# Will this change to a Trainium2 kernel pass its check?

The kernel runs 3 model parts in a row (opt350, modernb, gemma1b) on the 8 cores of one Trainium2 chip. It is written with Tile and Bass and kept as a source tree under src/, which a build step joins into one file. The check builds it, runs it in the instruction-level simulator with the race detector on, and compares the outputs with a reference. The source before the change passes.

## The change

~~~diff
--- a/src/common/consts.py
+++ b/src/common/consts.py
@@ -65,6 +65,11 @@
             nc.vector.tensor_copy(out=self.same[m][:], in_=pat[:, i])
             nc.vector.tensor_reduce(out=t[:], in_=self.ident[:].rearrange("p (j r) -> p j r", r=m), axis=AX, op=ALU.add)
             self.range_of[m] = t
+        self.odd = {}
+        for m in (32, 64):
+            n, t = 192 // m, A.small.tile([P, 96], F32, name=f"odd{m}", bufs=1)
+            self.odd[m], source = t, self.same[m][:, :m].rearrange("p (q two) -> p q two", two=2)[:, :, 1]
+            nc.vector.tensor_copy(out=t[:].rearrange("p (n q) -> p n q", n=n), in_=source.unsqueeze(1).to_broadcast([P, n, m // 2]))
         self.folds = A.small.tile([P, P], BF16, name="folds", bufs=1)
         shape = [P, 4, 2, 16]
         ranges = self.range_of[32][:].unsqueeze(2).unsqueeze(3).to_broadcast(shape)
--- a/src/common/tiled.py
+++ b/src/common/tiled.py
@@ -1,4 +1,5 @@
 from src.common.base import ALU, BF16, F32, P
+from src.common.lanes import At
 from src.common.norms import rsqrt
 class Rows:
     def __init__(self, m, D, ranges=None):
@@ -16,7 +17,7 @@
         for j in range(rows.ranges):
             lhsT, rhs = step(j)
             nc.tensor.matmul(out=out[rows.part(j)], lhsT=lhsT, rhs=rhs, start=first and i == 0, stop=last and i == n - 1, tile_position=(0, rows.m * j), skip_group_check=resume)
-def row_stats(ctx, pieces, m, eps, out, then=None):
+def row_stats(ctx, pieces, m, eps, out, then=None, elsewhere=None):
     nc, A = ctx.nc, ctx.arena
     stats = A.work("t_stats", [P, nc.vector.BN_STATS_DIM], F32)
     for rows, data in pieces:
@@ -28,9 +29,22 @@
     yield
     ps = A.bank([P, *shape[1:]])
     nc.tensor.matmul(out=ps[:], lhsT=ctx.consts.same[m][:n], rhs=slots[:n], start=True, stop=True)
+    if elsewhere is not None:
+        q = elsewhere.shape[1]
+        others = A.bank([q, *shape[1:]])
+        nc.tensor.matmul(out=others[:], lhsT=elsewhere[:n], rhs=slots[:n], start=True, stop=True)
     yield
     mv = A.work("t_mv", [P, 2], F32)
     nc.vector.bn_aggr(out=mv[:], in_=ps[:].rearrange("p j s -> p (j s)"))
+    if elsewhere is not None:
+        then(mv[:, 0:1])
+        centered = nc.busy["vector"]
+        of_rows = A.work("t_mv_rows", [P, 2], F32)
+        nc.vector.bn_aggr(out=of_rows[:q], in_=others[:].rearrange("p j s -> p (j s)"))
+        out += [mv[:, 0:1], rsqrt(nc, A, of_rows[:q, 1:2], q, eps)]
+        nc.apart()
+        yield At(centered)
+        return
     out += [mv[:, 0:1], rsqrt(nc, A, mv[:, 1:2], P, eps)]
     if then:
         nc.apart()
--- a/src/modernb/qkv.py
+++ b/src/modernb/qkv.py
@@ -1,6 +1,6 @@
 from src.common.base import ACT, ALU, BF16
 from src.common.lanes import FREE, SENT
-from src.common.tiled import accumulate_tiled, normalize, row_stats, transpose_rows
+from src.common.tiled import accumulate_tiled, row_stats, transpose_rows
 from src.modernb.keys import send_values
 from src.modernb.config import EPS, HH, KC, ROWS
 from src.opt350.config import BLOCKS
@@ -8,10 +8,10 @@
     nc, A, n = ctx.nc, ctx.arena, s.name
     y, hat, hT = A(f"o_y{s.block}"), A(f"m_hat{n}"), A(f"m_hT{n}")
     pieces = [(slice(0, 96), y[:96, :256])] if s.block == 0 else [(slice(0, 64), y[:64, :512]), (slice(64, 128), y[64:128, :256])]
-    width, stats = y.shape[1], []
-    yield from row_stats(ctx, pieces, BLOCKS[s.block].own, EPS, stats)
-    normalize(nc, hat[:, :width], y[:], *stats)
-    yield
+    width, stats, own = y.shape[1], [], BLOCKS[s.block].own
+    center = lambda mean: nc.vector.tensor_scalar(out=hat[:, :width], in0=y[:], scalar1=mean, scalar2=None, op0=ALU.subtract)
+    yield from row_stats(ctx, pieces, own, EPS, stats, center, ctx.consts.odd[own])
+    s.factor = stats[1]
     g = ctx.columns("modernb_g_a")
     if s.own < 32:
         nc.gpsimd.memset(hT[:], 0.0)
@@ -37,10 +37,14 @@
     yield FREE
     v = A(f"m_v{s.name}")
     for j in range(3):
-        nc.scalar.copy(out=v[:, ROWS.cols(j)], in_=ps[32 * j : 32 * j + s.own])
+        rows = slice(32 * j, 32 * j + s.own)
+        nc.scalar.activation(out=v[:, ROWS.cols(j)], in_=ps[rows], func=ACT.Copy, scale=s.factor[rows])
     send_values(ctx, s)
 def qkv(ctx, s):
     yield ctx.stream.need("m_wq", "m_wk", "m_wv")
+    table = ctx.m["rope"][s.name]
+    ctx.nc.vector.tensor_scalar(out=table[:], in0=table[:], scalar1=s.factor, scalar2=None, op0=ALU.mult)
+    yield FREE
     both = slice(0, 2) if s.block == 0 else slice(1, 2)
     yield from heads(ctx, s, both, values(ctx, s))
 def queries(ctx, s):
--- a/src/schedule.py
+++ b/src/schedule.py
@@ -1,4 +1,5 @@
 from contextlib import ExitStack
+from itertools import islice
 from types import SimpleNamespace
 from src.common.arena import Arena
 from src.common.consts import Consts
@@ -74,7 +75,7 @@
         "o_attn1b": lambda: [attend1b()],
         "o_sum0": lambda: [finish.finish(ctx, B0)],
         "o_mix1": lambda: [attend1c(), proj.exchange_mix(ctx, B1)],
-        "m_norm0": lambda: [m_keys.send_fast_rows(ctx), m_qkv.norm(ctx, SET0)],
+        "m_norm0": lambda: [norm_and_rows(ctx)],
         "m_qkv0": lambda: [m_qkv.qkv(ctx, SET0)],
         "m_keys0": lambda: [m_keys.exchange(ctx, SET0)],
         "o_proj1": lambda: [proj.project(ctx, B1)],
@@ -128,6 +129,11 @@
 IDENTITY, START = 0.6, 16.0
 def room():
     yield FREE
+def norm_and_rows(ctx):
+    norm = m_qkv.norm(ctx, SET0)
+    yield from islice(norm, 2)
+    yield from m_keys.send_fast_rows(ctx)
+    yield from norm
 def behind(ctx, stage):
     ctx.stream.sent(stage)
     yield FREE
~~~

## Review

The change moves the rsqrt factor of the norm into the rope table and the value copy, and adds tiles and a second bank. What do the current lines of src/modernb/qkv.py do with hat, hT, the rope table and the values?

~~~text
$ cat -n src/modernb/qkv.py | sed -n '1,80p'
1	from src.common.base import ACT, ALU, BF16
2	from src.common.lanes import FREE, SENT
3	from src.common.tiled import accumulate_tiled, normalize, row_stats, transpose_rows
4	from src.modernb.keys import send_values
5	from src.modernb.config import EPS, HH, KC, ROWS
6	from src.opt350.config import BLOCKS
7	def norm(ctx, s):
8	    nc, A, n = ctx.nc, ctx.arena, s.name
9	    y, hat, hT = A(f"o_y{s.block}"), A(f"m_hat{n}"), A(f"m_hT{n}")
10	    pieces = [(slice(0, 96), y[:96, :256])] if s.block == 0 else [(slice(0, 64), y[:64, :512]), (slice(64, 128), y[64:128, :256])]
11	    width, stats = y.shape[1], []
12	    yield from row_stats(ctx, pieces, BLOCKS[s.block].own, EPS, stats)
13	    normalize(nc, hat[:, :width], y[:], *stats)
14	    yield
15	    g = ctx.columns("modernb_g_a")
16	    if s.own < 32:
17	        nc.gpsimd.memset(hT[:], 0.0)
18	    ps = transpose_rows(ctx, hat[:, :width], width // 128)
19	    yield
20	    if s.block == 0:
21	        odd = ps[:, :, :96].rearrange("p c (j t two) -> p j c t two", j=3, two=2)[:, :, :, :, 1]
22	        gain = g.rearrange("p (j c) -> p j c", c=2).unsqueeze(3).to_broadcast([128, 3, 2, 16])
23	        nc.vector.tensor_tensor(out=hT[:, :, :16].rearrange("p (j c) t -> p j c t", c=2), in0=odd, in1=gain, op=ALU.mult)
24	        yield
25	        return
26	    for j, c in ((0, 4), (1, 2)):
27	        odd = ps[:, :c, 64 * j : 64 * j + 64].rearrange("p c (t two) -> p c t two", two=2)[:, :, :, 1]
28	        k = slice(4 * j, 4 * j + c)
29	        nc.vector.tensor_tensor(out=hT[:, k], in0=odd, in1=g[:, k].unsqueeze(2).to_broadcast([128, c, 32]), op=ALU.mult)
30	    yield
31	def products(ctx, s, out, which):
32	    hT, w = ctx.arena(f"m_hT{s.name}"), ctx.arena(f"m_w{'qkv'[which]}")
33	    accumulate_tiled(ctx.nc, ROWS, out, [lambda j, k=k: (hT[:, k], w[:, k, ROWS.cols(j)]) for k in range(KC)])
34	def values(ctx, s):
35	    nc, A, ps = ctx.nc, ctx.arena, ctx.arena.bank([96, 256])
36	    products(ctx, s, ps[:], 2)
37	    yield FREE
38	    v = A(f"m_v{s.name}")
39	    for j in range(3):
40	        nc.scalar.copy(out=v[:, ROWS.cols(j)], in_=ps[32 * j : 32 * j + s.own])
41	    send_values(ctx, s)
42	def qkv(ctx, s):
43	    yield ctx.stream.need("m_wq", "m_wk", "m_wv")
44	    both = slice(0, 2) if s.block == 0 else slice(1, 2)
45	    yield from heads(ctx, s, both, values(ctx, s))
46	def queries(ctx, s):
47	    yield from heads(ctx, s, slice(0, 1), ())
48	    yield SENT
49	def heads(ctx, s, which, between):
50	    A, n = ctx.arena, which.stop - which.start
51	    bank = A.bank([96, n, 256])
52	    held = s.block == 1 and A.hold(bank)
53	    for i in range(n):
54	        products(ctx, s, bank[:, i], which.start + i)
55	        yield FREE
56	    yield from between
57	    yield from turn(ctx, s, bank, which, held)
58	def turn(ctx, s, bank, which, held):
59	    nc, A, n, W = ctx.nc, ctx.arena, s.name, which.stop - which.start
60	    table = ctx.m["rope"][n]
61	    t, u, out = A(f"m_turn{n}"), A(f"m_cross{n}"), A(f"m_qk{n}")
62	    src = bank[:].rearrange("p w (h two e) -> p (w h) two e", two=2, e=32)
63	    flat = lambda x: x[:, :W].rearrange("p w h two e -> p (w h) two e")
64	    cos = table[:, 0].unsqueeze(1).unsqueeze(1).to_broadcast([96, W * HH, 2, 32])
65	    nc.vector.tensor_tensor(out=flat(t), in0=src, in1=cos, op=ALU.mult)
66	    for half in range(2):
67	        sin = table[:, 1 + half].unsqueeze(1).to_broadcast([96, W * HH, 32])
68	        nc.vector.tensor_tensor(out=flat(u)[:, :, half], in0=src[:, :, 1 - half], in1=sin, op=ALU.mult)
69	    nc.vector.tensor_tensor(out=out[:, :W].rearrange("p w (h two e) -> p (w h) two e", two=2, e=32), in0=flat(t), in1=flat(u), op=ALU.add)
70	    held and A.free(held)
71	    yield
72	    ps = A.bank([64, W, HH, 96], BF16)
73	    for w in range(W):
74	        for h in range(HH):
75	            nc.tensor.transpose(ps[:, w, h], out[:, w, 64 * h : 64 * h + 64], ctx.consts.ident[:96, :96])
76	    yield
77	    own = lambda w: ps[:, w].rearrange("p h (j t) -> p h j t", t=32)[:, :, :, : s.own]
78	    send = A(f"m_send{n}")
79	    if which.start == 0:
80	        qT, rows = A(f"m_qT{n}"), slice(0, 32) if s.block == 0 else slice(32, 64)
~~~

The new odd matrices are built from same[m] in src/common/consts.py. What shape and content does same[m] have, and where are its tiles placed?

~~~text
$ cat -n src/common/consts.py | sed -n '1,80p'
1	from src.common.base import ALU, AX, BF16, F32, MASKED, P
2	from src.common.lanes import FREE
3	class Consts:
4	    def __init__(self, ctx):
5	        self.ctx, self.nc, self.arena = ctx, ctx.nc.real, ctx.arena
6	        self.ident = self.make("ident", [P, P], [[-1, P]])
7	        self.causal = self.arena("causal")
8	        self.nc.gpsimd.memset(self.causal[:], 0.0)
9	        self.select(self.causal[:], [[-1, P]], 0, 1, ALU.is_ge, MASKED)
10	        self.ones = self.arena.small.tile([P, P], BF16, name="ones", bufs=1)
11	        self.nc.gpsimd.memset(self.ones[:], 1.0)
12	        self.first_row, self.rest_rows = self.make("first_row", [3, 64], [[0, 64]]), self.make("rest_rows", [3, 64], [[0, 64]], 1.0, 0.0)
13	        for eps in (1e-5, 1e-6):
14	            self.arena.const(eps)
15	    def select(self, ap, pattern, base, mult, op, fill):
16	        self.nc.gpsimd.affine_select(out=ap, in_=ap, pattern=pattern, compare_op=op, fill=fill, base=base, channel_multiplier=mult)
17	    def make(self, name, shape, pattern, other=0.0, here=1.0):
18	        t = self.arena.small.tile(list(shape), BF16, name=name, bufs=1)
19	        self.nc.gpsimd.memset(t[:], other)
20	        self.select(t[:], pattern, 0, 1, ALU.not_equal, here)
21	        return t
22	    def core_number(self):
23	        self.number = self.arena("core_number")
24	        self.ctx.stream.load("core_number", [(self.number[:], self.nc.partition_id_tensor[:, :].to_broadcast([P, 1]))])
25	    def core_register(self):
26	        self.pid = self.nc.sync.partition_id()
27	        self.ctx.stream.issued += 2.5
28	    def own_gaps(self):
29	        self.gaps = {m: self.arena(f"own_gap{m}") for m in (32, 64)}
30	        for t in self.gaps.values():
31	            m, pattern = t.shape[2], [[P, t.shape[1]], [-1, t.shape[2]]]
32	            self.nc.gpsimd.iota(t[:], pattern=pattern, base=0, channel_multiplier=1, allow_small_or_imprecise_dtypes=True)
33	    def own_rows(self):
34	        A, gpsimd, self.own = self.arena, self.nc.gpsimd, {}
35	        self.core = A("core")
36	        gpsimd.tensor_copy(out=self.core[:], in_=self.number[:])
37	        for n, tiles in ((16, 1), (32, 2), (64, 4)):
38	            gap, at = self.gaps[max(n, 32)], A.small.tile([P, 1], F32, name=f"first_own{n}", bufs=1)
39	            t = self.own[n] = A(f"own{n}")
40	            gpsimd.tensor_scalar(out=at[:], in0=self.core[:], scalar1=float(n), scalar2=None, op0=ALU.mult)
41	            if n < t.shape[2]:
42	                gpsimd.memset(t[:], 0.0)
43	            gpsimd.tensor_scalar(out=t[:, :, :n], in0=gap[:, :tiles, :n], scalar1=at[:], scalar2=None, op0=ALU.is_equal)
44	    def products(self):
45	        nc, A, ident = self.ctx.nc, self.arena, self.ident
46	        rep = {}
47	        for m in (16, 32, 64):
48	            t = rep[m] = A(f"rep{m}")
49	            nc.vector.tensor_copy(out=t[:].rearrange("r (k q) -> r k q", q=m), in_=ident[:m, :m].unsqueeze(1).to_broadcast([m, P // m, m]))
50	        yield FREE
51	        pat = A.bank([P, 2, P], tag="mix")
52	        for i, m in enumerate((32, 64)):
53	            nc.tensor.matmul(out=pat[:, i], lhsT=rep[m][:], rhs=rep[m][:], start=True, stop=True)
54	        one = A.bank([P, 16], tag="turn")
55	        nc.tensor.matmul(out=one[:], lhsT=rep[16][:], rhs=ident[:16, :16], start=True, stop=True)
56	        nc.vector.memset(A("o_qT")[:], 0.0)
57	        self.pat, self.one = pat, one
58	        self.ctx.lanes.warm(4, 0.218)
59	        yield FREE
60	    def more_products(self):
61	        nc, A, pat, one = self.ctx.nc, self.arena, self.pat, self.one
62	        self.same, self.range_of = {}, {}
63	        for i, m in enumerate((32, 64)):
64	            self.same[m], t = A.small.tile([P, P], F32, name=f"same{m}", bufs=1), A.small.tile([P, P // m], F32, name=f"range_of{m}", bufs=1)
65	            nc.vector.tensor_copy(out=self.same[m][:], in_=pat[:, i])
66	            nc.vector.tensor_reduce(out=t[:], in_=self.ident[:].rearrange("p (j r) -> p j r", r=m), axis=AX, op=ALU.add)
67	            self.range_of[m] = t
68	        self.folds = A.small.tile([P, P], BF16, name="folds", bufs=1)
69	        shape = [P, 4, 2, 16]
70	        ranges = self.range_of[32][:].unsqueeze(2).unsqueeze(3).to_broadcast(shape)
71	        nc.vector.tensor_tensor(out=self.folds[:].rearrange("p (j s t) -> p j s t", s=2, t=16), in0=one[:].unsqueeze(1).unsqueeze(1).to_broadcast(shape), in1=ranges, op=ALU.mult)
72	        self.group = A.small.tile([P, 4, 64], BF16, name="group", bufs=1)
73	        nc.vector.memset(self.group[:], 0.0)
74	        for g in range(4):
75	            nc.vector.tensor_copy(out=self.group[:, g, 16 * g : 16 * g + 16], in_=one[:])
76	        yield FREE
~~~

same[m] holds ones where the row indices agree modulo m, so odd[m] picks odd rows. The list of stage m_norm0 goes from two generators to one in src/schedule.py. What does each stage stand beside?

~~~text
$ cat -n src/schedule.py | sed -n '1,80p'
1	from contextlib import ExitStack
2	from types import SimpleNamespace
3	from src.common.arena import Arena
4	from src.common.consts import Consts
5	from src.common.exchange import Exchange
6	from src.common.gelu import COMMON_SET, load_table
7	from src.common.lanes import FLIGHTS, FREE, Lanes, Meter, ordered
8	from src.common.pipeline import Pipeline, Steps
9	from src.common.stream import Stream
10	from src.gemma1b import attention as g_attention
11	from src.gemma1b import ffn as g_ffn
12	from src.gemma1b import finish as g_finish
13	from src.gemma1b import load as g_load
14	from src.gemma1b import plan as g_plan
15	from src.gemma1b import qkv as g_qkv
16	from src.modernb import attention as m_attention
17	from src.modernb import ffn as m_ffn
18	from src.modernb import finish as m_finish
19	from src.modernb import keys as m_keys
20	from src.modernb import load as m_load
21	from src.modernb import plan as m_plan
22	from src.modernb import qkv as m_qkv
23	from src.modernb import tables as m_tables
24	from src.modernb.config import FAST, SET0, SET1
25	from src.opt350 import attention, ffn, finish, load, proj, qkv
26	from src.opt350 import plan as opt_plan
27	from src.opt350.config import BLOCKS
28	B0, B1 = BLOCKS
29	PHASES = [
30	    ("o_load", "", "", ""),
31	    ("", "", "o_qkv0 o_attn0", ""),
32	    ("m_load_a", "o_proj0 o_gather0 o_ffn0", "o_xT1 windows o_qkv1 o_own o_attn1", "ropes"),
33	    ("m_load_f", "o_sum0 m_norm0 m_qkv0 m_keys0", "o_attn1b o_mix1 o_proj1 o_gather1", "g_tables"),
34	    ("g_load_k", "m_attnf", "o_ffn1", ""),
35	    ("", "m_projf m_ffnf g_in", "g_gains m_mask1 switch o_sum1 behind_sum1", "g_keys behind_g_keys"),
36	    ("g_load_w", "g_qkv g_rope", "room", ""),
37	    ("g_load_o", "g_scores g_mix", "m_norm1 m_qkv1", ""),
38	    ("g_load_d", "g_swap o_y0 g_proj", "m_keys1 m_q1", ""),
39	    ("", "g_up g_down g_out", "m_attn0 m_attn1 m_proj1 m_hid1 m_ffn", "m_proj0 m_hid0"),
40	    ("", "", "m_out", ""),
41	]
42	PHASE_OF = {name: i for i, row in enumerate(PHASES) for names in row for name in names.split()}
43	NEEDS = {
44	    "o_proj0": "o_own", "m_norm0": "windows ropes", "g_scores": "g_keys", "switch": "m_keys0",
45	    "g_qkv": "switch g_tables", "m_keys1": "switch", "behind_sum1": "g_in",
46	    "g_swap": "switch", "g_up": "m_qkv1", "m_attn0": "m_keys0", "m_proj0": "m_attn0",
47	    "m_hid0": "m_attn1", "m_hid1": "m_hid0", "m_ffn": "h_of_g_up",
48	}
49	FASTER = {"g_up": "m_attn1", "o_sum0": "o_proj1", "g_rope": "m_keys1"}
50	REQUIRES = {name: f"{NEEDS.get(name, '')} {FASTER.get(name, '')}" for name in {**NEEDS, **FASTER}}
51	TURNS = {"o_ffn0": ("o_attn1b", "o_mix1"), "m_proj0": ("m_attn1",)}
52	BACK = {"o_proj0": -1.0, "m_proj0": 0.1, "m_hid0": 0.1}
53	LOADS = {
54	    "o_x100": "m_wq m_wk m_wv o_g_a1", "o_part0": "m_wgate o_g_m1 o_b_m1", "o_x110": "m_wo g_raw", "m_keys0": "m_wup | m_wdown g_wqkv g_k",
55	    "o_part1": "g_v", "o_sum1": "g_wdown0", "g_keys": "g_wgate", "m_keys1": "| g_wo", "g_mix": "g_wup g_wdown1",
56	}
57	def stages(ctx):
58	    attend1, attend1b, attend1c = attention.in_parts(ctx, B1)
59	    m_attend0, m_attend1 = m_attention.in_parts(ctx)
60	    return {
61	        "o_qkv0": lambda: [ctx.consts.products(), qkv.transpose_x(ctx, B0), ctx.consts.more_products(), qkv.queries_keys(ctx, B0, ctx.columns.turn)],
62	        "o_attn0": lambda: [attention.attend(ctx, B0), proj.exchange_mix(ctx, B0)],
63	        "o_xT1": lambda: [qkv.transpose_x(ctx, B1)],
64	        "o_own": lambda: [proj.own_rows(ctx, b) for b in BLOCKS],
65	        "windows": lambda: [m_tables.windows(ctx)],
66	        "ropes": lambda: [m_tables.ropes(ctx)],
67	        "g_gains": lambda: [g_load.gains(ctx)],
68	        "g_tables": lambda: [g_load.constants(ctx)],
69	        "o_qkv1": lambda: [qkv.queries_keys(ctx, B1)],
70	        "o_proj0": lambda: [proj.project(ctx, B0)],
71	        "o_gather0": lambda: [proj.gather_x1(ctx, B0)],
72	        "o_ffn0": lambda: [ffn.up(ctx, B0), ffn.down(ctx, B0)],
73	        "o_attn1": lambda: [attend1()],
74	        "o_attn1b": lambda: [attend1b()],
75	        "o_sum0": lambda: [finish.finish(ctx, B0)],
76	        "o_mix1": lambda: [attend1c(), proj.exchange_mix(ctx, B1)],
77	        "m_norm0": lambda: [m_keys.send_fast_rows(ctx), m_qkv.norm(ctx, SET0)],
78	        "m_qkv0": lambda: [m_qkv.qkv(ctx, SET0)],
79	        "m_keys0": lambda: [m_keys.exchange(ctx, SET0)],
80	        "o_proj1": lambda: [proj.project(ctx, B1)],
~~~

The hazards to weigh are: the life of s.factor, double scaling of the rope table, its rows, and the PSUM bank order. The factor that qkv later reads is the return value of rsqrt, as the diff shows. Which tile does rsqrt in src/common/norms.py return, and does it accept q rows?

~~~text
$ cat -n src/common/norms.py | sed -n '1,70p'
1	from src.common.base import ACT, F32
2	def rsqrt(nc, arena, src, rows, eps, scale=1.0, n=1):
3	    rstd = arena.work(f"rstd{n}", [128, n], F32)
4	    nc.scalar.activation(out=rstd[:rows], in_=src, func=ACT.Ln, bias=arena.const(eps)[:rows], scale=scale)
5	    nc.scalar.activation(out=rstd[:rows], in_=rstd[:rows], func=ACT.Exp, scale=-0.5)
6	    return rstd[:rows]
~~~

rsqrt returns a slice of work tile rstd1, and src/common/norms.py line 3 names it by n, so users that leave n at 1 ask for the same name. How many slots do work tiles rstd1, t_mv and t_mv_rows get in src/common/arena.py, and how do banks rotate?

~~~text
$ cat -n src/common/arena.py | sed -n '79,158p'
79	    def shares(self, b, q):
80	        at, to = self.offsets[b.name], self.offsets[q.name]
81	        return b is not q and at < to + q.bytes and to < at + b.bytes
82	    def can_make(self, name):
83	        return all(self.bufs[q].dies in self.traced for q in self.before[name])
84	    def can_start(self, stage):
85	        return all(self.can_make(b.name) for b in self.bufs.values() if b.born == stage and b.name not in self.tiles)
86	    def blockers(self, stage):
87	        return {b.name: [q for q in self.before[b.name] if self.bufs[q].dies not in self.traced] for b in self.bufs.values() if b.born == stage and not self.can_make(b.name)}
88	    def open(self, stack):
89	        tc = self.tc
90	        self.pool = stack.enter_context(tc.tile_pool(name="plan", bufs=1))
91	        self.small = stack.enter_context(tc.tile_pool(name="work", bufs=2))
92	        self.banks = stack.enter_context(tc.tile_pool(name="banks", bufs=1, space=bass.MemoryType.PSUM))
93	    def __call__(self, name):
94	        b = self.bufs[name]
95	        lo, hi = self.phase_of[b.born], self.phase_of[b.dies]
96	        assert lo <= self.now <= hi, f"{name} lives in phases {lo}..{hi} ({b.born}..{b.dies}), used in {self.now}"
97	        if name not in self.tiles:
98	            busy = [q for q in self.before[name] if self.bufs[q].dies not in self.traced]
99	            assert not busy, f"{name} lies on bytes of {busy}, which are still in use"
100	            self.tiles[name] = self.pool.tile(list(b.shape), b.dtype, name=name, offset=self.offsets[name])
101	        return self.tiles[name]
102	    def slot(self, name):
103	        n = self.turns[name] = self.turns.get(name, -1) + 1
104	        t = self(name)
105	        return t[:, n % t.shape[1]]
106	    def work(self, name, shape, dtype, bufs=2):
107	        name = f"{name}_{self.lane}"
108	        return self.small.tile(list(shape), dtype, name=name, tag=name, bufs=bufs)
109	    def const(self, value):
110	        if value not in self.consts:
111	            t = self.consts[value] = self.small.tile([128, 1], F32, name=f"const{len(self.consts)}", bufs=1)
112	            self.tc.nc.gpsimd.memset(t[:], value)
113	        return self.consts[value]
114	    def bank(self, shape, dtype=F32, tag="any"):
115	        tag = {
116	            ("fast", "any"): "fast", ("fast", "mix"): "fast", ("fast", "x2"): "turn",
117	            ("main", "any"): "main", ("main", "x2"): "mix", ("side", "any"): "main", ("side", "x2"): "main",
118	        }.get((self.lane, tag), tag)
119	        if tag not in ("main", "borrowed"):
120	            at = {"fast": self.fast_turn, "turn": 6, "mix": 7}[tag]
121	            if tag == "fast":
122	                at = 9 - at if at in self.held else at
123	                assert at not in self.held, "both banks of the fast lane are held"
124	                self.fast_turn, self.bank_count[at] = 9 - at, 1
125	            return self.bank_at(at, shape, dtype)
126	        return self.bank_at(self.take(1), shape, dtype)
127	    def next_bank(self, count=1):
128	        free = [at for at in range(0, MAIN_BANKS, count) if not {at, at + count - 1} & (self.unread | self.held)]
129	        return min(free, key=lambda at: max(map(self.bank_order.index, (at, at + count - 1))), default=None)
130	    def used(self, banks):
131	        self.bank_order = [at for at in self.bank_order if at not in banks] + sorted(banks)
132	    def take(self, count):
133	        at = self.next_bank(count)
134	        assert at is not None, f"no bank is free: {self.unread} are not read yet, {self.held} are held"
135	        self.used({at, at + count - 1})
136	        self.unread |= {at, at + count - 1}
137	        self.bank_count[at] = count
138	        return at
139	    def idle_bank(self, now):
140	        banks = [at for at in (4, 5) if self.fast_rests and at not in self.held] + [self.next_bank()]
141	        at = next((at for at in banks if at is not None and self.quiet[at] <= now), None)
142	        return None if at is None else self.bank_at(at, [128, BANK_F32], F32)
143	    def bank_pair(self):
144	        return self.bank_at(self.take(2), [128, 2 * BANK_F32], F32)
145	    def was_read(self, name, until):
146	        if name.startswith("bank"):
147	            at = int(name[4:].split("_")[0])
148	            banks = {at, at + self.bank_count.get(at, 1) - 1}
149	            for b in banks:
150	                self.quiet[b] = max(self.quiet[b], until)
151	            if at < MAIN_BANKS:
152	                self.unread -= banks
153	                self.used(banks)
154	    def hold(self, tile):
155	        self.held.add(int(tile[:].tensor.name[4:].split("_")[0]))
156	        return tile
157	    def free(self, tile):
158	        self.held.remove(int(tile[:].tensor.name[4:].split("_")[0]))
~~~

The new branch yields At(centered) with a time from nc.busy, and is sliced by islice in src/schedule.py. How do the lanes in src/common/lanes.py treat a yielded At, FREE or a bare yield?

~~~text
$ cat -n src/common/lanes.py | sed -n '80,159p'
80	                self.warm(min(n, WARM_MOST), one)
81	    def lighter(self):
82	        return "vector" if self.busy["vector"] <= self.busy["scalar"] + 0.1 else "scalar"
83	class Lanes:
84	    def __init__(self, ctx):
85	        self.ctx, self.ready = ctx, {"fast": 0.0, "main": 0.0, "side": 0.0}
86	        ctx.nc.warm = self.warm
87	        self.ended = dict(self.ready)
88	    def at_least(self, time):
89	        busy = self.ctx.nc.busy
90	        self.ctx.nc.clock.shift(max(0.0, time - busy["tensor"]))
91	        for clock in (busy, self.ready):
92	            for name in clock:
93	                clock[name] = max(clock[name], time)
94	    def step(self, lane, stages):
95	        meter, arena = self.ctx.nc, self.ctx.arena
96	        name, gen = stages[0]
97	        arena.now, arena.lane = arena.phase_of[name], lane
98	        meter.ready, meter.last = self.ready[lane], None
99	        if lane == "fast":
100	            arena.fast_rests = False
101	        try:
102	            says = next(gen)
103	        except StopIteration:
104	            stages.pop(0)
105	            arena.traced.add(name)
106	            return
107	        if meter.last is not None:
108	            self.ended[lane] = meter.busy[meter.last]
109	        if says == FREE:
110	            return
111	        if isinstance(says, At):
112	            self.ready[lane] = max(self.ready[lane], says.time)
113	            return
114	        end = max(self.ready[lane], self.ended[lane])
115	        if says == SENT:
116	            arena.fast_rests |= lane == "fast"
117	            says = FLIGHTS.get(name, FLIGHT if lane == "fast" else FLIGHT_MAIN)
118	        self.ready[lane] = end + (says or 0.0)
119	    def arrival(self, stage):
120	        meter = self.ctx.nc
121	        return At(max(meter.ready, meter.busy[meter.last]) + FLIGHTS.get(stage, FLIGHT))
122	    def startable(self, stages):
123	        if not stages:
124	            return False
125	        name, gen = stages[0]
126	        arena = self.ctx.arena
127	        if name not in self.started:
128	            if not all(r in arena.traced for r in self.requires.get(name, "").split()) or not arena.can_start(name):
129	                return False
130	            self.started.add(name)
131	        return True
132	    def run(self, todo, requires, turns={}, back={}):
133	        busy = self.ctx.nc.busy
134	        self.requires, self.started, picked = requires, set(), None
135	        while any(todo.values()):
136	            now = max(busy["tensor"], busy["vector"] - LEAD, busy["scalar"] - LEAD)
137	            lanes = [lane for lane in ("fast", "main", "side") if self.startable(todo[lane])]
138	            assert lanes, ("no lane can go on", {stages[0][0]: self.ctx.arena.blockers(stages[0][0]) for stages in todo.values() if stages})
139	            start = {lane: max(self.ready[lane], now if lane != "fast" else 0.0) for lane in lanes}
140	            pick = min(lanes, key=lambda lane: start[lane] + back.get(todo[lane][0][0], BACK[lane]))
141	            mains = todo["main"][0][0] if "main" in lanes else None
142	            if pick == picked == "fast" and mains in turns.get(todo["fast"][0][0], ()):
143	                pick = "main"
144	            elif pick == picked == "main" and "side" in lanes and mains in turns.get(todo["side"][0][0], ()) and self.ready["side"] <= now:
145	                pick = "side"
146	            picked = pick
147	            self.step(pick, todo[pick])
148	    def warm(self, n, one=0.13):
149	        ctx, meter = self.ctx, self.ctx.nc
150	        ps, ones = ctx.arena.idle_bank(meter.busy["tensor"]), ctx.consts.ones[:].unsqueeze(1).to_broadcast([128, 2, 128])
151	        if ps is None:
152	            return
153	        for _ in range(n):
154	            meter.real.tensor.matmul(out=ps[:, :FILL].rearrange("p (k c) -> p k c", k=2), lhsT=ctx.consts.ident[:], rhs=ones, start=True, stop=True)
155	            meter.busy["tensor"] += one
156	            meter.clock.add(meter.busy["tensor"], FILL)
157	def ordered(tc):
158	    E = mybir.EngineType
159	    return tc.manual_schedule(engines={E.PE, E.Activation, E.DVE, E.Pool})
~~~

The rope table is scaled in place by the change, so every writer and reader counts. It is fetched at line 60 of qkv.py, and the ropes stage makes it in src/modernb/tables.py. Are all 96 rows written, and is there one table per set?

~~~text
$ cat -n src/modernb/tables.py | sed -n '1,70p'
1	from src.common.base import ACT, ALU, BF16, F32, MASKED, P
2	from src.common.lanes import FREE
3	from src.common.tiled import accumulate_tiled
4	from src.modernb.config import FAST_KEYS, HH, REACH, ROWS, SETS
5	def load_rope(ctx):
6	    raw = ctx.arena("m_raw")
7	    source = lambda name: ctx.ins[f"modernb_{name}"][:, :].rearrange("(k p) c -> p k c", p=P)
8	    ctx.stream.load("m_raw", [(raw[:, :, n], source(name)) for n, name in enumerate(("cos", "sin"))])
9	def rope(ctx, s):
10	    nc, A, raw, pick = ctx.nc, ctx.arena, ctx.arena("m_raw"), ctx.consts.own[s.own]
11	    ps, first = A.bank([96, 2, 32]), 0 if s.block == 0 else 1
12	    accumulate_tiled(nc, ROWS, ps, [lambda j, k=k: (pick[:, k], raw[:, first + k]) for k in range(pick.shape[1])])
13	    t = A.small.tile([96, 3, 32], F32, name=f"m_rope{s.name}", bufs=1)
14	    nc.vector.tensor_copy(out=t[:, 0], in_=ps[:, 0])
15	    nc.vector.tensor_scalar(out=t[:, 1], in0=ps[:, 1], scalar1=-1.0, scalar2=None, op0=ALU.mult)
16	    nc.vector.tensor_copy(out=t[:, 2], in_=ps[:, 1])
17	    return t
18	def windowed(ctx, name, gap, here=0.0):
19	    nc = ctx.nc
20	    t = ctx.arena.small.tile(list(gap.shape), BF16, name=name, bufs=1)
21	    nc.scalar.activation(out=gap[:], in_=gap[:], func=ACT.Square, bias=here, scale=1.0)
22	    nc.vector.tensor_scalar(out=t[:], in0=gap[:], scalar1=float(REACH**2), scalar2=MASKED, op0=ALU.is_gt, op1=ALU.mult)
23	    return t
24	def gaps(ctx):
25	    iota = lambda ap, pattern, base, mult=1: ctx.nc.real.gpsimd.iota(ap, pattern=pattern, base=base, channel_multiplier=mult, allow_small_or_imprecise_dtypes=True)
26	    gap = ctx.arena("m_gap")
27	    iota(gap[:, :128], [[-1, 128]], 0)
28	    for h in range(2):
29	        iota(gap[:, 128 + 128 * h : 256 + 128 * h], [[-32, 8], [-1, 16]], -128 - 16 * h)
30	    iota(ctx.arena("m_gapf")[:], [[0, 4], [-1, FAST_KEYS]], 1, 2)
31	def picks(ctx):
32	    ctx.m["pick"] = out = {}
33	    for name, m, ranges, cols, step in (("0", 32, 3, 32, 2), ("1", 64, 2, 32, 2), ("fast", 32, 3, 8, 4)):
34	        t = ctx.arena.small.tile([P, ranges, cols], BF16, name=f"m_pick{name}", bufs=1)
35	        used = min(cols, m // step)
36	        ctx.nc.real.gpsimd.memset(t[:], 0.0)
37	        ctx.consts.select(t[:, :, :used], [[-m, ranges], [-step, used]], 1 - step, 1, ALU.not_equal, 1.0)
38	        out[name] = t
39	def windows(ctx):
40	    nc, m = ctx.nc, ctx.m
41	    here = ctx.arena.work("m_here", [64, 1], F32)
42	    for s, rows, first in ((SETS[0], slice(0, 32), 0.0), (SETS[1], slice(32, 64), 96.0)):
43	        nc.vector.tensor_scalar(out=here[rows], in0=ctx.consts.core[rows], scalar1=float(s.own), scalar2=first, op0=ALU.mult, op1=ALU.add)
44	    m["window"] = {"own": windowed(ctx, "m_window", ctx.arena("m_gap"), here[:])}
45	    yield FREE
46	    m["window"]["f"] = windowed(ctx, "m_windowf", ctx.arena("m_gapf"))
47	    mask(ctx, SETS[0])
48	    yield FREE
49	def mask1(ctx):
50	    mask(ctx, SETS[1])
51	    yield FREE
52	def mask(ctx, s):
53	    nc, window, shape = ctx.nc.real, ctx.m["window"]["own"], [64, 8, 3 * HH, 16]
54	    keys = ctx.arena(f"m_all{s.name}")[64:]
55	    if s.block == 0:
56	        parts = [(keys.rearrange("p r (w f t) -> p w r f t", w=2, t=16)[:, 1], window[:, :128])]
57	    else:
58	        out = keys.rearrange("p r (f u t) -> p u r f t", u=2, t=16)
59	        parts = [(out[:, u], window[:, 128 + 128 * u : 256 + 128 * u]) for u in range(2)]
60	    for out, src in parts:
61	        nc.gpsimd.tensor_copy(out=out, in_=src.rearrange("p (r t) -> p r t", t=16).unsqueeze(2).to_broadcast(shape))
62	def ropes(ctx):
63	    ctx.m["rope"] = {}
64	    for s in SETS[:2]:
65	        ctx.m["rope"][s.name] = rope(ctx, s)
66	        yield FREE
~~~

In tables.py each of two sets has its own F32 table whose copies take all 96 rows, and arena.work names tiles per lane with two slots. The diff interleaves send_fast_rows with the norm and scales the values before send_values. What do these and the exchange in src/modernb/keys.py wait on and yield?

~~~text
$ cat -n src/modernb/keys.py | sed -n '1,80p'
1	from src.common.lanes import FREE, SENT
2	def send_fast_rows(ctx):
3	    nc, A, y, pick = ctx.nc, ctx.arena, ctx.arena("o_y0"), ctx.m["pick"]["fast"]
4	    out = A("m_ysend")
5	    for lo, hi in ((0, 2), (2, 3)):
6	        ps = A.bank([8, hi - lo, 256])
7	        for j in range(lo, hi):
8	            nc.tensor.matmul(out=ps[:, j - lo], lhsT=pick[:, j], rhs=y[:], start=True, stop=True)
9	        nc.scalar.copy(out=out[:, 256 * lo : 256 * hi], in_=ps[:].rearrange("p j c -> p (j c)"))
10	    ctx.exchange.send("m_keys0", A("m_yall")[:], out[:], gather="R v c -> S (R v) c")
11	    yield FREE
12	def send_values(ctx, s):
13	    A, send, v = ctx.arena, ctx.exchange.send, ctx.arena(f"m_v{s.name}")
14	    if s.block == 0:
15	        send("m_keys0", A("m_vall0")[:], v[:], gather="R t c -> S (R t) c")
16	        return
17	    for h in range(2):
18	        send("m_keys1", A("m_vall1")[:, h], v[16 * h : 16 * h + 16], gather="R t c -> S (R t) c")
19	def exchange(ctx, s):
20	    sent, name = ctx.arena(f"m_send{s.name}"), f"m_keys{s.name}"
21	    flat = sent[:].rearrange("p w h j t -> p (w h j t)") if s.block == 0 else sent[:, 1].rearrange("p h j t -> p (h j t)")
22	    ctx.exchange.send(name, ctx.arena(f"m_all{s.name}")[:64], flat, gather="R p f -> S p R f")
23	    ctx.exchange.arrive(name)
24	    yield SENT if s.block == 0 else FREE
~~~

The first 80 lines of schedule.py did not show which column of PHASES is which lane. To which lanes do the columns belong, and how is the stage order given to the run?

~~~text
$ cat -n src/schedule.py | sed -n '157,215p'
157	def run(tc, ins, outs, stack):
158	    arena = Arena(tc, opt_plan.BUFS + m_plan.BUFS + g_plan.BUFS, PHASE_OF)
159	    arena.open(stack)
160	    ctx = SimpleNamespace(tc=tc, nc=Meter(tc.nc, arena), ins=ins, outs=outs, arena=arena, m={})
161	    ctx.stream, ctx.lanes = Stream(ctx, LOADS), Lanes(ctx)
162	    ctx.pipeline = [Steps(ctx), Pipeline(ctx, "main")]
163	    make = stages(ctx)
164	    order = lambda lane: [(name, whole(make[name])) for row in PHASES for name in row[lane].split()]
165	    with ordered(tc), ExitStack() as ctx.collective:
166	        first_loads(ctx)
167	        arena.traced |= {"o_load"}
168	        arena.now = PHASE_OF["o_qkv0"]
169	        ctx.exchange = opt_exchanges(ctx)
170	        ctx.exchange.open(ctx.collective)
171	        ctx.consts.own_rows()
172	        main = order(2)
173	        start, main = main[:2], main[2:]
174	        ctx.lanes.at_least(IDENTITY)
175	        ctx.lanes.run({"fast": [], "main": start, "side": []}, REQUIRES)
176	        ctx.lanes.at_least(START)
177	        ctx.lanes.ready["fast"] = START + FLIGHTS["o_mix0"]
178	        ctx.lanes.run({"fast": order(1), "main": main, "side": order(3)}, REQUIRES, TURNS, BACK)
179	        assert not ctx.stream.queue, list(ctx.stream.queue)
180	def whole(make):
181	    for gen in make():
182	        yield from gen
~~~

PHASES columns 1, 2 and 3 are the fast, main and side lanes, so m_norm0 runs in the fast lane, where banks alternate between 4 and 5 without unread guards. islice lets send_fast_rows take both before bn_aggr reads them: after the second yield of norm the reads of ps and others are still untraced, while send_fast_rows takes two banks. Where do the docs treat a tile whose slot a later tile took?

~~~text
$ grep -rnE 'releas|stale|deadlock|evict' docs
(library or docs, not printed)
~~~

Lines 246 and 281 of docs/trainium-docs/programming-models/02-tile.md were named for releases. Which lines of that page describe tiles placed with an offset and the manual order?

~~~text
$ grep -rnE 'offset=|manual_schedule|earlier tile|later tile|accessor' docs/trainium-docs/programming-models/02-tile.md
(library or docs, not printed)
~~~

Grep pointed to lines 29 to 69 of 02-tile.md: the first write waits for the last use of what was written there earlier. Which line of the page gives waits for the last use of the earlier tile?

~~~text
$ cat -n docs/trainium-docs/programming-models/02-tile.md | sed -n '46,68p'
(library or docs, not printed)
~~~

Line 48 gives waits for last use; here bn_aggr is on the vector engine, the send matmuls on the tensor engine. The two odd tiles add 2 x 96 x 4 = 768 bytes a partition to the small pool, and SBUF room stays open for lack of a total.

## Verdict

1. The change centers hat, moves rstd into the rope table and the value copy, and puts send_fast_rows between the statistics matmuls and bn_aggr.
2. Banks: m_norm0 is in the fast lane (schedule.py 164, 178). Arena.bank alternates 4 and 5 without unread guards, so the two send banks take those of ps and others before their readers are written. 02-tile.md 48 adds a wait for the last use. The tensor engine then waits for bn_aggr on the vector engine. A cycle needs a vector instruction between that depends on a later matmul. send_fast_rows has none, and its FREE leaves ready["fast"] unchanged (lanes.py 109-110), so lines 139-147 pick fast again. This weighs most and comes out as a stall.
3. rstd1 has two slots per lane (arena.py 106-108). m_norm0 and m_qkv0, as m_norm1 and m_qkv1, are neighbours in one lane, so no other rstd1 tile of that lane is asked for while s.factor is in use.
4. Each set has its own F32 table (tables.py 13, 64-65), scaled once in qkv; m_q1 comes after it.
5. Rows: odd[32] repeats 16 odd rows six times, odd[64] 32 rows three times, matching 32j+t. hT padding is zero.
6. Open: SBUF room for the 768 more bytes of the two odd tiles and for t_mv_rows, Copy with a tile scale, and main-bank pressure in m_norm1; each is likely fine.

Forecast: passes.

## The check

~~~text
tile_stack_opt350_modernb_gemma1b.py: 40 modules, 2215 lines
Relative error of output 0 in the simulator: 4.012e-03
Relative error of output 1 in the simulator: 6.233e-03
Relative error of output 2 in the simulator: 9.058e-03
1 passed
~~~

## What the pass rests on

The check passed with relative errors 4.012e-03, 6.233e-03 and 9.058e-03. The send matmuls take the fast lane's banks before bn_aggr, written later on the vector engine, has read them. Does the build stop if the send's copies move onto that same vector engine?

The send matmul waits for bn_aggr, and that is harmless in this kernel while no vector instruction written between depends on the matmul or on a later one; the copies of keys.py line 9 run on the scalar engine. With those copies on the vector engine, each stands ahead of bn_aggr and waits for the matmul, which waits for bn_aggr: a cycle that the ordered vector queue cannot leave.

~~~diff
--- a/src/modernb/keys.py
+++ b/src/modernb/keys.py
@@ -6,7 +6,7 @@
         ps = A.bank([8, hi - lo, 256])
         for j in range(lo, hi):
             nc.tensor.matmul(out=ps[:, j - lo], lhsT=pick[:, j], rhs=y[:], start=True, stop=True)
-        nc.scalar.copy(out=out[:, 256 * lo : 256 * hi], in_=ps[:].rearrange("p j c -> p (j c)"))
+        nc.vector.tensor_copy(out=out[:, 256 * lo : 256 * hi], in_=ps[:].rearrange("p j c -> p (j c)"))
     ctx.exchange.send("m_keys0", A("m_yall")[:], out[:], gather="R v c -> S (R v) c")
     yield FREE
 def send_values(ctx, s):
~~~

The build should stop with a deadlock from Tile's scheduler: the send matmul waits for the slot of a fast bank, whose reader bn_aggr stands behind the send's vector copy.

~~~text
tile_stack_opt350_modernb_gemma1b.py: 40 modules, 2215 lines
E   concourse.bass_interp.DeadlockException: Deadlock detected!
E   Tile g_wo_2087 (needed by I-5018, InstRemoteWaitInc from src/common/stream.py:29) is waiting for a slot of tag 'offset=145600 bytes=18432 bufs=1 align_bytes=32' of pool 'plan' (bufs=1); live tiles on the bytes of that tag's free slots: m_wk_693, m_wv_698.
E   Tile bank5_1222 (needed by I-1223, InstMatmult from src/common/lanes.py:48) is waiting for a slot of tag 'offset=10240 bytes=2048 bufs=1 align_bytes=32' of pool 'banks' (bufs=1); all of that tag's slots are held by bank5_1210.
E   Tile g_wdown0_1915 (needed by I-5013, InstRemoteWaitInc from src/common/stream.py:29) is waiting for a slot of tag 'offset=0 bytes=9216 bufs=1 align_bytes=32' of pool 'plan' (bufs=1); live tiles on the bytes of that tag's free slots: o_partR1_292, o_x11_1183.
E   If the tiles on a line above must be live at the same time, raise bufs= for their tag or give some of them another tag.
E   If tiles on the same bytes must be live at the same time, give one of them other bytes, for example with offset= or a larger ring window.
Core 0 deadlocked waiting for tile slot g_wo_2087 (space=SB, bytes=2359296, tag=Some("offset=145600 bytes=18432 bufs=1 align_bytes=32_plan_95")) in I-5018
Core 0 deadlocked waiting for tile slot bank5_1222 (space=PSUM, bytes=262144, tag=Some("offset=10240 bytes=2048 bufs=1 align_bytes=32_banks_101")) in I-1223
Core 0 deadlocked waiting for tile slot g_wdown0_1915 (space=SB, bytes=1179648, tag=Some("offset=0 bytes=9216 bufs=1 align_bytes=32_plan_95")) in I-5013
(cores stuck: [0]; every core's waits and its program are in check.log)
1 failed
~~~

## Why

In norm_and_rows (src/schedule.py), send_fast_rows takes the fast lane's banks 4 and 5 again before the bn_aggr instructions on ps and others are written. By 02-tile.md, the first write to a tile placed with offset= waits for the last use of tiles written before it on the same bytes, so the send matmuls wait for bn_aggr. The send's copies run on the scalar engine, and the changed kernel passed. With these copies on the vector engine, ahead of bn_aggr, the build stopped in Tile's scheduler, bank5_1222 waiting for bank5_1210. The message does not name that bank's reader. In these runs the build deadlocked where vector copies of the send matmuls stood ahead of the bn_aggr those matmuls awaited, and passed where no such copy stood there.

Read before the verdict: src/modernb/qkv.py:1-80, src/common/consts.py:1-80, src/schedule.py:1-80, src/common/norms.py:1-70, src/common/arena.py:79-158, src/common/lanes.py:80-159, src/modernb/tables.py:1-70, src/modernb/keys.py:1-80, src/schedule.py:157-215, docs/trainium-docs/programming-models/02-tile.md:46-68.
